# Will this change to a Trainium2 kernel pass its check?

The kernel runs 3 model parts in a row (eva02, sana, gemma270) on the 8 cores of one Trainium2 chip. It is written with Tile and Bass and kept as a source tree under src/, which a build step joins into one file. The check builds it, runs it in the instruction-level simulator with the race detector on, and compares the outputs with a reference. The source before the change passes.

## The change

~~~diff
--- a/src/common/exchange.py
+++ b/src/common/exchange.py
@@ -1,27 +1,31 @@
 from concourse import mybir
 from concourse.replica_groups import get_cc_xor_peer_info
 from src.common.ops import GROUPS
-NAMES = ("h0", "h1", "h2", "h3", "mix", "h_mlp", "stats", "part", "states", "h2_s", "part_s", "tokens", "x2", "parts", "y0", "y1")
+NAMES = ("h0", "h1", "h2", "h3", "mix", "h_mlp", "stats", "part", "states", "h2_s", "part_s", "tokens", "x2", "parts", "y0", "y1", "sent")
 PAIR_INC = 16
 class Exchange:
     def __init__(self, tc, cc):
         self.tc, self.cc, self.sem = tc, cc, dict(zip(NAMES, cc.sems))
     def gather(self, name, out, in_, pattern="R p f -> S p R f", block=False):
-        inc = self.cc.remote_dma_broadcast_einops(out, in_, remote_sem=self.sem[name], repeat=pattern)
-        self.cc.wait_inc(self.sem[name], inc, acquire=[out], block_collective=block)
+        self._broadcast(name, out, in_, block, repeat=pattern)
     def swap(self, name, out, in_, pattern="R P S F -> S P R F", block=False):
-        inc = self.cc.remote_dma_broadcast_einops(out, in_, remote_sem=self.sem[name], rearrange=pattern)
+        self._broadcast(name, out, in_, block, rearrange=pattern)
+    def _broadcast(self, name, out, in_, block, **how):
+        inc = self.cc.remote_dma_broadcast_einops(out, in_, remote_sem=self.sem[name], local_sem=self.sem["sent"], **how)
+        self.cc.wait_inc(self.sem["sent"], self.tc.nc.gpsimd.remote_dma_broadcast_local_sem_inc, acquire_for_writing=[in_], block_collective=True)
         self.cc.wait_inc(self.sem[name], inc, acquire=[out], block_collective=block)
     def _arms(self):
         for arm in self.tc.SwitchCoreId([mybir.EngineType.Pool]):
             core = arm.logical % 128
             yield core % 8, lambda x, arm=arm, core=core: get_cc_xor_peer_info(core, x, node_id_4=arm.node_id_4)
-    def _send(self, name, out, in_, peer):
-        self.cc.remote_dma(out, in_, remote_sem=self.sem[name], pid=peer.peer_pid, routing_id=peer.peer_routing_id, dma_engine_mask=peer.peer_dma_mask)
-    def to_partner(self, name, out, in_, block=False):
+    def _send(self, name, out, in_, peer, **how):
+        self.cc.remote_dma(out, in_, remote_sem=self.sem[name], pid=peer.peer_pid, routing_id=peer.peer_routing_id, dma_engine_mask=peer.peer_dma_mask, **how)
+    def to_partner(self, name, out, in_):
         for _, route in self._arms():
-            self._send(name, out, in_, route(1))
-        self.cc.wait_inc(self.sem[name], PAIR_INC, acquire=[out], block_collective=block)
+            peer = route(1)
+            self._send(name, out, in_, peer, local_sem=self.sem["sent"])
+            self.cc.wait_inc(self.sem["sent"], bin(peer.peer_dma_mask).count("1"), acquire_for_writing=[in_], block_collective=True)
+        self.cc.wait_inc(self.sem[name], PAIR_INC, acquire=[out])
     def to_first(self, name, slot, in_):
         for rank, route in self._arms():
             if rank:
~~~

## Review

The diff rewrites gather, swap and to_partner in src/common/exchange.py around one shared semaphore named sent. What does the whole file look like before the change, including to_first and the methods after the hunk, and which of them send without a local semaphore?

~~~text
$ cat -n src/common/exchange.py | sed -n '1,60p'
1	from concourse import mybir
2	from concourse.replica_groups import get_cc_xor_peer_info
3	from src.common.ops import GROUPS
4	NAMES = ("h0", "h1", "h2", "h3", "mix", "h_mlp", "stats", "part", "states", "h2_s", "part_s", "tokens", "x2", "parts", "y0", "y1")
5	PAIR_INC = 16
6	class Exchange:
7	    def __init__(self, tc, cc):
8	        self.tc, self.cc, self.sem = tc, cc, dict(zip(NAMES, cc.sems))
9	    def gather(self, name, out, in_, pattern="R p f -> S p R f", block=False):
10	        inc = self.cc.remote_dma_broadcast_einops(out, in_, remote_sem=self.sem[name], repeat=pattern)
11	        self.cc.wait_inc(self.sem[name], inc, acquire=[out], block_collective=block)
12	    def swap(self, name, out, in_, pattern="R P S F -> S P R F", block=False):
13	        inc = self.cc.remote_dma_broadcast_einops(out, in_, remote_sem=self.sem[name], rearrange=pattern)
14	        self.cc.wait_inc(self.sem[name], inc, acquire=[out], block_collective=block)
15	    def _arms(self):
16	        for arm in self.tc.SwitchCoreId([mybir.EngineType.Pool]):
17	            core = arm.logical % 128
18	            yield core % 8, lambda x, arm=arm, core=core: get_cc_xor_peer_info(core, x, node_id_4=arm.node_id_4)
19	    def _send(self, name, out, in_, peer):
20	        self.cc.remote_dma(out, in_, remote_sem=self.sem[name], pid=peer.peer_pid, routing_id=peer.peer_routing_id, dma_engine_mask=peer.peer_dma_mask)
21	    def to_partner(self, name, out, in_, block=False):
22	        for _, route in self._arms():
23	            self._send(name, out, in_, route(1))
24	        self.cc.wait_inc(self.sem[name], PAIR_INC, acquire=[out], block_collective=block)
25	    def to_first(self, name, slot, in_):
26	        for rank, route in self._arms():
27	            if rank:
28	                self._send(name, slot(rank), in_, route(rank))
29	    def on_first(self, name, out):
30	        for rank, route in self._arms():
31	            if rank == 0:
32	                core = route.__defaults__[1]
33	                total = sum(bin(get_cc_xor_peer_info(core + r, r).peer_dma_mask).count("1") for r in range(1, 8))
34	                self.cc.wait_inc(self.sem[name], total, acquire=[out])
35	                yield core
36	def buffers(t):
37	    return [t[n][:] for n in ("b0", "b1", "b2", "b3", "own", "h2T_par", "stat_par", "part_in", "every", "h2T_s_par", "part_s_in", "x_in", "x2_all", "parts")]
38	def opened(tc, t, rows):
39	    return tc.collective(replica_groups=GROUPS, shared_outs=buffers(t) + [r[:, :] for r in rows], sems=len(NAMES))
~~~

Lines 9-24 wait on the remote semaphore alone and block only by the caller's flag; line 39 opens the collective with len(NAMES) semaphores, so the change asks for one more. Lines 27-28 send without a local semaphore. Following the methods in the diff: which calls in src/ use gather, swap, to_partner, to_first, block or wait_inc?

~~~text
$ grep -rnE '\.gather\(|\.swap\(|to_partner\(|to_first\(|on_first\(|block=|wait_inc|opened\(|Exchange\(|local_sem|acquire_for_writing|collective' src
src/sana/layer.py:26:    ex.gather("states", t["every"][:], t["state"][:])
src/sana/layer.py:89:    ex.swap("tokens", t["x_in"][:], t["hand"][:].rearrange("p s k b -> p s (k b)"), block=True)
src/schedule.py:40:    with exchange.opened(env.tc, t, [y0.rows, y1.rows]) as cc:
src/schedule.py:41:        ex = exchange.Exchange(env.tc, cc)
src/schedule.py:45:        ex.to_partner("h2_s", t["h2T_s_par"][:], t["h2T_s"][:])
src/schedule.py:47:        ex.to_partner("part_s", t["part_s_in"][:], t["part_s"][:])
src/common/outputs.py:8:        ex.to_first(self.name, lambda rank: self.rows[slot(rank) * 128:slot(rank) * 128 + 128, :], self.tile[:, 0:self.width])
src/common/outputs.py:11:        for _ in ex.on_first(self.name, self.rows[:, :]):
src/common/exchange.py:9:    def gather(self, name, out, in_, pattern="R p f -> S p R f", block=False):
src/common/exchange.py:11:        self.cc.wait_inc(self.sem[name], inc, acquire=[out], block_collective=block)
src/common/exchange.py:12:    def swap(self, name, out, in_, pattern="R P S F -> S P R F", block=False):
src/common/exchange.py:14:        self.cc.wait_inc(self.sem[name], inc, acquire=[out], block_collective=block)
src/common/exchange.py:21:    def to_partner(self, name, out, in_, block=False):
src/common/exchange.py:24:        self.cc.wait_inc(self.sem[name], PAIR_INC, acquire=[out], block_collective=block)
src/common/exchange.py:25:    def to_first(self, name, slot, in_):
src/common/exchange.py:29:    def on_first(self, name, out):
src/common/exchange.py:34:                self.cc.wait_inc(self.sem[name], total, acquire=[out])
src/common/exchange.py:38:def opened(tc, t, rows):
src/common/exchange.py:39:    return tc.collective(replica_groups=GROUPS, shared_outs=buffers(t) + [r[:, :] for r in rows], sems=len(NAMES))
src/gemma270/layer.py:17:    ex.gather("x2", t["x2_all"][:], t["x2_g"][:].rearrange("p k b -> p (k b)"))
src/gemma270/layer.py:25:    ex.gather("parts", t["parts"][:], t["part"][:])
src/eva02/layer.py:7:        ex.to_partner(f"h{i}", t[f"b{i}"][:], t[f"a{i}"][:])
src/eva02/layer.py:10:    ex.swap("mix", t["own"][:], t["mix"][:])
src/eva02/layer.py:14:    ex.to_partner("h_mlp", t["h2T_par"][:], t["h2T"][:])
src/eva02/layer.py:18:    ex.to_partner("stats", t["stat_par"][:], t["stat"][:])
src/eva02/layer.py:22:    ex.to_partner("part", t["part_in"][:], t["part_out"][:])
~~~

From the names wait_inc, acquire_for_writing and local_sem in the diff: where in lib/concourse are they defined, and where is block_collective or the local increment of a broadcast handled?

~~~text
$ grep -rnE 'acquire_for_writing|remote_dma_broadcast_local_sem_inc|block_collective|def wait_inc|def collective\(|def remote_dma' lib/concourse
(library or docs, not printed)
~~~

lib/concourse/tile.py lines 607-806 hold the collective's contract and wait_inc, and lib/concourse/open_sends.py line 656 holds a refusal; in src/, eva02, sana, gemma270 and schedule.py all send. From those hits: what does tile.py say of a local semaphore shared by several sends, and of a wait inside or outside a core arm?

~~~text
$ cat -n lib/concourse/tile.py | sed -n '600,679p'
(library or docs, not printed)
~~~

The grep placed wait_inc at lib/concourse/tile.py line 727 and its blocking form at lines 746-806. From acquire_for_writing and block_collective in the diff: which writers does the wait hold, and where does the wait execute?

~~~text
$ cat -n lib/concourse/tile.py | sed -n '727,806p'
(library or docs, not printed)
~~~

The grep over src/ showed schedule.py line 40 opening the collective and lines 45 and 47 sending to the partner. From those hits: in what order do the branches issue their sends?

~~~text
$ cat -n src/schedule.py | sed -n '1,70p'
1	from src.common import exchange
2	from src.common.outputs import Gathered
3	from src.eva02 import layer as eva02_layer
4	from src.eva02 import loads as eva02_loads
5	from src.eva02 import plan as eva02_plan
6	from src.gemma270 import layer as gemma_layer
7	from src.gemma270 import loads as gemma_loads
8	from src.gemma270 import plan as gemma_plan
9	from src.sana import layer as sana_layer
10	from src.sana import loads as sana_loads
11	from src.sana import plan as sana_plan
12	def add_loads(env):
13	    e, s, g = (lambda n: env.ins["eva02_" + n]), (lambda n: env.ins["sana_" + n]), (lambda n: env.ins["gemma270_" + n])
14	    eva, sana, st = eva02_loads.loads(e), sana_loads.loads(s), env.stream
15	    st.add(eva[:1])
16	    st.fence("start")
17	    st.add(eva[1:10])
18	    st.add(gemma_loads.keys(g, 0))
19	    st.add(eva[10:])
20	    st.fence("h_mlp")
21	    st.add(gemma_loads.keys(g, 1))
22	    st.add(sana[:5])
23	    st.fence("stats")
24	    st.add(sana[5:7])
25	    st.fence("part")
26	    st.add(sana[7:13])
27	    st.fence("states")
28	    st.add(sana[13:14])
29	    st.add(gemma_loads.keys(g, 2))
30	    st.add(sana[14:17])
31	    st.add(gemma_loads.keys(g, 3))
32	    st.add(sana[17:19])
33	    st.fence("h2_s")
34	    st.add(sana[19:])
35	    st.add(gemma_loads.weights(g))
36	def run(env, outs):
37	    add_loads(env)
38	    t = env.arena.place_all(eva02_plan.PLAN | sana_plan.PLAN | gemma_plan.plan())
39	    y0, y1 = (Gathered(env, f"y{i}", t[n], w, outs[i]) for i, (n, w) in enumerate((("y", 1024), ("y1", 1152))))
40	    with exchange.opened(env.tc, t, [y0.rows, y1.rows]) as cc:
41	        ex = exchange.Exchange(env.tc, cc)
42	        sana_layer.enter_section(env, t, ex, eva02_layer.run(env, t, ex))
43	        up = sana_layer.attention_section(env, t, ex)
44	        y0.send(ex)
45	        ex.to_partner("h2_s", t["h2T_s_par"][:], t["h2T_s"][:])
46	        down = sana_layer.up_section(env, t, ex, up)
47	        ex.to_partner("part_s", t["part_s_in"][:], t["part_s"][:])
48	        y0.store(ex)
49	        sana_layer.down_section(env, t, ex, down)
50	        y1.send(ex)
51	        y1.store(ex)
52	        gemma_layer.attention_section(env, t, ex)
53	        gemma_layer.mlp_sections(env, t, ex, outs[2])
~~~

tile.py 632-667 answers with several rules for a local slot, among them that the sending arm also announces the increment and that Pool executes a wait for the sends ahead of the next REBASE; acquire_for_writing in wait_inc holds this core's later writes of the named source. schedule.py 42-53 gives the order of sections. Hazards opened: source bytes overwritten by neighbours, Pool blocking, sent counts. Which tiles does eva02 send, and what follows the sends?

~~~text
$ cat -n src/eva02/layer.py | sed -n '1,60p'
1	from src.eva02 import attention, gate, hidden, mlp_in, own_norm
2	def run(env, t, ex):
3	    section, g = env.lanes.section, lambda n: env.ins["eva02_" + n]
4	    with section("e_norm") as s:
5	        own_norm.run(env, s, t, g)
6	    for i in range(4):
7	        ex.to_partner(f"h{i}", t[f"b{i}"][:], t[f"a{i}"][:])
8	    with section("e_attention") as s:
9	        attention.run(env, s, t)
10	    ex.swap("mix", t["own"][:], t["mix"][:])
11	    env.stream.settle()
12	    with section("e_out") as s:
13	        loads = mlp_in.run(env, s, t)
14	    ex.to_partner("h_mlp", t["h2T_par"][:], t["h2T"][:])
15	    env.stream.settle()
16	    with section("e_gate") as s:
17	        gate.rest(env, s, t, loads)
18	    ex.to_partner("stats", t["stat_par"][:], t["stat"][:])
19	    env.stream.settle()
20	    with section("e_down") as s:
21	        loads = hidden.down_partner(env, s, t)
22	    ex.to_partner("part", t["part_in"][:], t["part_out"][:])
23	    env.stream.settle()
24	    return loads
~~~

schedule.py line 38 places every tile from eva02_plan.PLAN, sana_plan.PLAN and gemma_plan.plan() in one arena. From that line: which sources and receive buffers does eva02_plan.PLAN place, and at which offsets?

~~~text
$ cat -n src/eva02/plan.py | sed -n '1,60p'
1	from src.common.ops import BF16, F32
2	PLAN = {
3	    "trig": ([128, 2, 1024], BF16, "work", 0),
4	    "expand": ([128, 2, 1024], BF16, "work", 4096),
5	    "angles": ([128, 2, 8, 32], BF16, "work", 8192),
6	    "raw": ([128, 3, 1024], BF16, "work", 9216),
7	    "x4": ([128, 4, 1024], BF16, "work", 15360),
8	    "xh": ([128, 2, 1024], BF16, "work", 9216),
9	    "w_gain": ([128, 3, 8, 128], BF16, "work", 23552),
10	    "turn_a": ([128, 2, 512], F32, "work", 15360),
11	    "turn_b": ([128, 2, 512], F32, "work", 19456),
12	    "probs": ([128, 6, 2, 512], BF16, "work", 23552),
13	    "recip": ([128, 512], F32, "work", 35840),
14	    "x_own": ([128, 1024], BF16, "work", 39936),
15	    "xh_m": ([128, 1024], BF16, "work", 37888),
16	    "bias": ([128, 3], F32, "work", 44032),
17	    "bias16": ([128, 8], BF16, "work", 44064),
18	    "x2": ([128, 1024], F32, "work", 0),
19	    "h2T": ([128, 8, 128], BF16, "land", 17472),
20	    "silu": ([128, 3, 448], BF16, "work", 6144),
21	    "hid": ([128, 2, 1344], BF16, "work", 8832),
22	    "hidT": ([128, 2, 11, 128], BF16, "work", 14208),
23	    "y": ([128, 1152], BF16, "work", 19840),
24	    "part_out": ([128, 1024], BF16, "work", 37888),
25	    "stat": ([128, 2, 18], F32, "consts", 5952),
26	    "stat_all": ([128, 2, 2, 18], F32, "consts", 6112),
27	    "own": ([128, 8, 128], BF16, "land", 0),
28	    "h2T_par": ([128, 8, 128], BF16, "land", 2048),
29	    "part_in": ([128, 1024], BF16, "land", 4096),
30	    "stat_par": ([128, 2, 18], F32, "land", 6144),
31	    "val": ([128, 8, 128], BF16, "cache", 18432),
32	    "qk": ([128, 2, 1024], BF16, "cache", 20480),
33	    "m_row": ([128, 1024], BF16, "cache", 24576),
34	    "mix": ([128, 8, 128], BF16, "cache", 26624),
35	    "max_part": ([128, 8, 2, 2], F32, "cache", 28672),
36	    "max_neg": ([128, 2, 8], BF16, "cache", 28800),
37	    "max_t": ([128, 4, 2], F32, "cache", 28864),
38	}
39	PLAN |= {f"{h}{i}": ([128, 8, 128], BF16, "cache", 8192 * n + 2048 * i) for n, h in enumerate("ab") for i in range(4)}
~~~

eva02/plan.py places mix at cache 26624, h2T at land 17472, part_out at work 37888 and stat at consts 5952; layer.py 11-23 calls env.stream.settle after the sends of lines 10, 14, 18 and 22. Open: source bytes written again, a refusal of 17 semaphores (line 39), Pool blocking. From place_all, settle and sems: where in src/ are the arena and the stream, and what semaphore ring is asked for?

~~~text
$ grep -rnE 'TileContext|[^.]sem[a-z_]*=|def (place_all|place|settle|fence|add|_[a-z]+)\(self|alloc_tile|tile_pool|\.tile\(|gpsimd|\.wait_|dma_start|scheduler' src
src/sana/enter.py:80:    s.pool.sig(nc.gpsimd.memset(t["vv"][:, :, 32:33], 1.0))
src/sana/enter.py:81:    s.pool.sig(nc.gpsimd.memset(t["bd"][:], 0.0))
src/common/rowbias.py:11:            queue.dma_start(out=self.tile[p:p + 1, at:at + n], in_=vec[:].unsqueeze(0)).then_inc(self.landed, 16)
src/common/rowbias.py:13:        s.pe.wait_dma(self.landed, 16 * len(self.entries))
src/common/outputs.py:12:            nc.gpsimd.dma_start(out=self.out[0:128, :], in_=self.tile[:, 0:self.width])
src/common/outputs.py:13:            nc.gpsimd.dma_start(out=self.out[128:1024, :], in_=self.rows[128:1024, :])
src/common/arena.py:14:    def place(self, name, shape, dtype, region, at):
src/common/arena.py:21:    def place_all(self, plan):
src/common/stream.py:13:    def add(self, loads):
src/common/stream.py:15:    def fence(self, name):
src/common/stream.py:34:            self.nc.sync.wait_ge(after[0].sem, after[1])
src/common/stream.py:42:                    self.nc.sync.wait_ge(lane.sem, count)
src/common/stream.py:45:                self.nc.sync.dma_start(out=pick(view), in_=src).then_inc(self.filled[n % SLOTS], 16)
src/common/stream.py:57:        s.pe.wait_dma(self.filled[n % SLOTS], self.target[n])
src/common/stream.py:64:    def settle(self):
src/common/lanes.py:12:            self.eng.wait_ge(other.sem, n)
src/common/lanes.py:14:        self.eng.wait_ge(sem, n)
src/common/lanes.py:18:            Lane(e, s) for e, s in zip((nc.tensor, nc.scalar, nc.vector, nc.gpsimd), sems)
src/common/consts.py:21:        queue.dma_start(out=self.full[:], in_=self.nc.inline_tensor(tables(), name="tables")[:, :, :]).then_inc(self.landed, 16)
src/common/consts.py:34:        s.dve.wait_dma(self.landed, 16)
src/common/vectors.py:14:            queue.wait_ge(s.dve.sem, s.dve.sig(self.nc.vector.memset(self.rows[:], 0.0)))
src/common/vectors.py:19:                queue.dma_start(out=self.rows[at:at + full, :], in_=vec[0:full * 128].rearrange("(k p) -> k p", p=128)).then_inc(self.landed, 16)
src/common/vectors.py:22:                queue.dma_start(out=self.rows[at + full:at + full + 1, :], in_=vec[vec.shape[0] - 128:].unsqueeze(0)).then_inc(self.landed, 16)
src/common/vectors.py:25:                queue.dma_start(out=self.rows[at + full:at + full + 1, 0:vec.shape[0] % 128], in_=vec[full * 128:].unsqueeze(0)).then_inc(self.landed, 16)
src/common/vectors.py:29:        s.pe.wait_dma(self.landed, self.total)
src/common/exchange.py:10:        inc = self.cc.remote_dma_broadcast_einops(out, in_, remote_sem=self.sem[name], repeat=pattern)
src/common/exchange.py:11:        self.cc.wait_inc(self.sem[name], inc, acquire=[out], block_collective=block)
src/common/exchange.py:13:        inc = self.cc.remote_dma_broadcast_einops(out, in_, remote_sem=self.sem[name], rearrange=pattern)
src/common/exchange.py:14:        self.cc.wait_inc(self.sem[name], inc, acquire=[out], block_collective=block)
src/common/exchange.py:15:    def _arms(self):
src/common/exchange.py:19:    def _send(self, name, out, in_, peer):
src/common/exchange.py:20:        self.cc.remote_dma(out, in_, remote_sem=self.sem[name], pid=peer.peer_pid, routing_id=peer.peer_routing_id, dma_engine_mask=peer.peer_dma_mask)
src/common/exchange.py:24:        self.cc.wait_inc(self.sem[name], PAIR_INC, acquire=[out], block_collective=block)
src/common/exchange.py:34:                self.cc.wait_inc(self.sem[name], total, acquire=[out])
src/common/exchange.py:39:    return tc.collective(replica_groups=GROUPS, shared_outs=buffers(t) + [r[:, :] for r in rows], sems=len(NAMES))
src/gemma270/hand.py:15:    n = s.pool.sig(nc.gpsimd.tensor_scalar(out=one, in0=one, scalar1=1.0, scalar2=None, op0=ADD))
src/gemma270/hand.py:16:    mul = lambda out, a, b, k=1.0: s.pool.sig(nc.gpsimd.tensor_scalar(out=out, in0=a, scalar1=b, scalar2=k, op0=MULT, op1=MULT))
src/gemma270/hand.py:27:        s.pool.sig(nc.gpsimd.tensor_scalar(out=t["mask"][:, 4 * b:4 * b + 4], in0=col, scalar1=MASK, scalar2=-MASK, op0=MULT, op1=ADD))
src/gemma270/hand.py:28:    n = s.pool.sig(nc.gpsimd.memset(t["k_new"][:], 0.0))
src/gemma270/layer.py:5:        s.pe.wait_dma(env.sem("values"), 16 * cache.VALUE_PARTS)
(59 lines in all)
~~~

src/common/exchange.py line 39 asks for sems=len(NAMES), which the change takes from 16 to 17 names by adding sent. From that line: where does lib/concourse/tile.py fix the size of the ring of collective semaphores, and what is the limit on sems?

~~~text
$ grep -rnE '[Cc]ollective_sem|COLLECTIVE_SEM|sems:? ?(int|<=|>|<)|num_sems|ring of collective|len\(.*ring|_hold_writers|def remote_dma\(|local_sem' lib/concourse/tile.py
(library or docs, not printed)
~~~

src/ gives stream.py line 45 (loads on sync), outputs.py lines 12-13 (stores on gpsimd) and arena.py 14-21, without a line that asks for a ring; lib/concourse/tile.py line 54 imports NUM_COLLECTIVE_SEM_LANES from tile_scheduler_rust. From that name: what value does it have, and where is the request for seventeen slots compared with it?

~~~text
$ grep -rnE 'NUM_COLLECTIVE_SEM_LANES|max_collective_sems|take_collective_sem|collective semaphores' lib/concourse
(library or docs, not printed)
~~~

The value of NUM_COLLECTIVE_SEM_LANES was not shown: the stub says int, tile.py 2038-2042 says the ring grows on demand up to it, so the seventeenth slot stays open. layer.py calls settle after sends, and stream.py line 45 loads on sync. Do these loads lie over sent sources, and what do settle and the fences wait for?

~~~text
$ cat -n src/common/stream.py | sed -n '1,75p'
1	from src.common.arena import BF16, SLOTS, SLOT
2	class Load:
3	    def __init__(self, shape, parts):
4	        self.shape, self.parts = shape, parts
5	class Stream:
6	    def __init__(self, tc, arena):
7	        self.nc, self.arena = tc.nc, arena
8	        self.filled = [tc.alloc_semaphore(f"filled{i}") for i in range(SLOTS)]
9	        self.level = [0] * SLOTS
10	        self.slots = [arena.place(f"slot{i}", [128, SLOT // 2], BF16, "ring", i * SLOT) for i in range(SLOTS)]
11	        self.fences = {}
12	        self.loads, self.issued, self.taken, self.credit, self.target = [], 0, 0, {}, {}
13	    def add(self, loads):
14	        self.loads += loads
15	    def fence(self, name):
16	        self.fences[name] = len(self.loads)
17	    def lift(self, name, s, lane, count):
18	        del self.fences[name]
19	        self.pump(s, after=(lane, count))
20	    def slot(self, n):
21	        return self.slots[n % SLOTS]
22	    def view(self, n):
23	        shape = self.loads[n].shape
24	        size = 1
25	        for d in shape:
26	            size *= d
27	        flat = self.slot(n)[:, 0:size]
28	        if len(shape) == 1:
29	            return flat
30	        names = " ".join("abc"[:len(shape)])
31	        return flat.rearrange(f"p ({names}) -> p {names}", **dict(zip("abc", shape)))
32	    def pump(self, s, upto=None, after=None):
33	        if after:
34	            self.nc.sync.wait_ge(after[0].sem, after[1])
35	        while self.issued < min([upto or len(self.loads), len(self.loads), *self.fences.values()]):
36	            n = self.issued
37	            if n >= SLOTS:
38	                if n - SLOTS not in self.credit:
39	                    return
40	                lane, count = self.credit[n - SLOTS]
41	                if lane is not None:
42	                    self.nc.sync.wait_ge(lane.sem, count)
43	            view = self.view(n)
44	            for pick, src in self.loads[n].parts:
45	                self.nc.sync.dma_start(out=pick(view), in_=src).then_inc(self.filled[n % SLOTS], 16)
46	                self.level[n % SLOTS] += 16
47	            self.target[n] = self.level[n % SLOTS]
48	            s.hold(s.pe, max(s.pe.n, 1), self.slot(n))
49	            self.issued += 1
50	    def peek(self, n):
51	        return self.view(n)
52	    def landed(self, n):
53	        return self.filled[n % SLOTS], self.target[n]
54	    def take(self, s):
55	        n = self.taken
56	        self.taken += 1
57	        s.pe.wait_dma(self.filled[n % SLOTS], self.target[n])
58	        s.late.append((self.slot(n), lambda: n in self.credit))
59	        return n, self.view(n)
60	    def give(self, s, n, count):
61	        self.credit[n] = (s.pe, count)
62	        s.hold(s.pe, count, self.slot(n))
63	        self.pump(s)
64	    def settle(self):
65	        self.credit = {n: (None, 0) for n in self.credit}
66	def by_rows(src, k0, k1, pick=lambda v: v, cols=None, step=1):
67	    src = src[:, :] if cols is None else src[:, cols]
68	    out = []
69	    for k in range(k0, k1, step):
70	        n = min(step, k1 - k)
71	        part = src[k * 128:(k + n) * 128, :].rearrange("(k p) c -> p k c", k=n)
72	        out.append((lambda v, a=k - k0, b=k - k0 + n: pick(v)[:, a:b], part))
73	    return out
~~~

stream.py line 10 puts load slots in region ring, apart from the work, land, cache and consts of eva02/plan.py; settle (64-65) only resets credits; fences hold back issue (35), and pump waits on lane counts (34 and 42). The question now: does the changed kernel run through with matching outputs?

## Verdict

1. The change gives gather, swap and to_partner the local semaphore sent. Previously Tile's own DMA-complete semaphore guarded each source (tile.py 632-635); the remote wait at exchange.py 11, 14 and 24 announced arrivals.
2. Source overwrite: with local_sem Tile tracks no completion. Now each wait on sent names in_ in acquire_for_writing, so later local writers wait (tile.py 742-745). This matches the contract at 643-648. The stream's loads lie in region ring (stream.py 10), apart from the eva02 sources in cache, land, work and consts (eva02/plan.py). Arena tracking and the sana and gemma270 plans were not read: open, low weight.
3. Shared count: Pool executes the wait after each send, and the token holds later sends behind it (tile.py 746-749). The next send's increments therefore cannot make up an earlier count. to_first keeps Tile's semaphore (exchange.py 27-28).
4. Deadlock: the wait counts this core's own sends, already issued; it precedes the arrival wait and needs no later send. settle resets credits and waits for nothing (stream.py 64-65).
5. REBASE: SwitchCoreId itself adds none (tile.py 662-664), and each wait on sent executes. The text around open_sends.py 656 was not read: open, low weight.
6. Refusal: NAMES grows from 16 to 17. The ring grows on demand up to NUM_COLLECTIVE_SEM_LANES (tile.py 2038-2042), whose value was not shown. This open risk weighs most; likely it fits.
7. Likely the kernel passes.

Forecast: passes.

## The check

~~~text
tile_stack_eva02_sana_gemma270.py: 47 modules, 1925 lines
Relative error of output 0 in the simulator: 4.780e-03
Relative error of output 1 in the simulator: 4.270e-03
Relative error of output 2 in the simulator: 5.740e-03
1 passed
~~~

## What the pass rests on

The run passed with relative errors of 4.780e-03, 4.270e-03 and 5.740e-03. acquire_for_writing in exchange.py guards the sources once Tile no longer tracks the sends. From the regions in eva02/plan.py: which tiles of the other plans lie in cache, land or consts over mix, h2T, stat or the a tiles?

~~~text
$ grep -rnE '"(cache|land|consts)", ' src
src/sana/plan.py:18:    "every": ([128, 8, 297], BF16, "land", 6336),
src/sana/plan.py:19:    "h2T_s_par": ([128, 9, 128], BF16, "land", 11104),
src/sana/plan.py:20:    "part_s_in": ([128, 1152], BF16, "land", 13408),
src/common/norm.py:3:    p = lambda n, w, o: arena.place(f"{name}_{n}", [128, w], F32, "consts", at + o)
src/common/consts.py:13:        self.full = arena.place("tables_f", [128, 2, 128], F32, "consts", 0)
src/common/consts.py:14:        self.half = arena.place("tables_b", [128, 3, 128], BF16, "consts", 1024)
src/common/consts.py:15:        self.small = arena.place("small", [128, 8], F32, "consts", 1792)
src/common/consts.py:17:        self.first = arena.place("first_rows", [128, 128], BF16, "consts", 6400)
src/common/vectors.py:9:        self.rows = arena.place(name + "_rows", [128, 128], BF16, "consts", at + 512)
src/common/vectors.py:10:        self.cols = arena.place(name + "_cols", [128, 128], F32, "consts", at)
src/gemma270/plan.py:15:    out = {"KT": ([128, 2, 2, 2176], BF16, "cache", 17408), "V": ([128, 2, 17, 256], BF16, "cache", 0),
src/gemma270/plan.py:16:           "x_in": ([128, 8, 10], BF16, "land", 15712), "x2_all": ([128, 8, 10], F32, "land", 15872), "parts": ([128, 8, 80], BF16, "land", 16192)}
src/eva02/plan.py:19:    "h2T": ([128, 8, 128], BF16, "land", 17472),
src/eva02/plan.py:25:    "stat": ([128, 2, 18], F32, "consts", 5952),
src/eva02/plan.py:26:    "stat_all": ([128, 2, 2, 18], F32, "consts", 6112),
src/eva02/plan.py:27:    "own": ([128, 8, 128], BF16, "land", 0),
src/eva02/plan.py:28:    "h2T_par": ([128, 8, 128], BF16, "land", 2048),
src/eva02/plan.py:29:    "part_in": ([128, 1024], BF16, "land", 4096),
src/eva02/plan.py:30:    "stat_par": ([128, 2, 18], F32, "land", 6144),
src/eva02/plan.py:31:    "val": ([128, 8, 128], BF16, "cache", 18432),
src/eva02/plan.py:32:    "qk": ([128, 2, 1024], BF16, "cache", 20480),
src/eva02/plan.py:33:    "m_row": ([128, 1024], BF16, "cache", 24576),
src/eva02/plan.py:34:    "mix": ([128, 8, 128], BF16, "cache", 26624),
src/eva02/plan.py:35:    "max_part": ([128, 8, 2, 2], F32, "cache", 28672),
src/eva02/plan.py:36:    "max_neg": ([128, 2, 8], BF16, "cache", 28800),
src/eva02/plan.py:37:    "max_t": ([128, 4, 2], F32, "cache", 28864),
src/eva02/plan.py:39:PLAN |= {f"{h}{i}": ([128, 8, 128], BF16, "cache", 8192 * n + 2048 * i) for n, h in enumerate("ab") for i in range(4)}
~~~

The passing run leaves the writers that follow each send to be named; part_out lies at work 37888 and two of the sana sources go out at schedule.py 45 and 47. From those lines: which sana tiles lie in work, and at which offsets, so that a later tile over a sent source can be found?

~~~text
$ grep -rnE '"work", ' src/sana
src/sana/plan.py:3:    "xh_s": ([128, 1152], BF16, "work", 0),
src/sana/plan.py:4:    "state": ([128, 297], BF16, "work", 2304),
src/sana/plan.py:5:    "rden": ([128, 3, 12], F32, "work", 2912),
src/sana/plan.py:6:    "hT_s": ([128, 9, 128], BF16, "work", 4096),
src/sana/plan.py:7:    "kk": ([128, 1152], BF16, "work", 6400),
src/sana/plan.py:8:    "vv": ([128, 36, 33], BF16, "work", 8704),
src/sana/plan.py:9:    "mix_s": ([128, 1152], BF16, "work", 11104),
src/sana/plan.py:10:    "mixT": ([128, 9, 128], BF16, "work", 13408),
src/sana/plan.py:11:    "bd": ([128, 9, 132], BF16, "work", 15712),
src/sana/plan.py:12:    "qT": ([128, 9, 128], BF16, "work", 22144),
src/sana/plan.py:13:    "x3": ([128, 1152], F32, "work", 26752),
src/sana/plan.py:14:    "hidT_s": ([128, 2, 12, 128], BF16, "work", 31360),
src/sana/plan.py:15:    "h2T_s": ([128, 9, 128], BF16, "work", 37888),
src/sana/plan.py:16:    "part_s": ([128, 1152], BF16, "work", 11104),
src/sana/plan.py:17:    "y1": ([128, 1152], BF16, "work", 22144),
~~~

gemma270/plan.py line 15 lays V at cache 0 and KT at cache 17408, over a0 to a3 and mix; sana/plan.py lays h2T_s at work 37888, where part_out was. From V and KT: which code writes them, on which queue, and after which section or exchange?

~~~text
$ grep -rnE 't\["(V|KT)"\]|cache\.(values|load|keys|V)|VALUE_PARTS|import.*cache|env\.sem\(|def section|tile_critical|def (run|rest|enter_section|attention_section|values)\(' src
src/sana/layer.py:2:from src.gemma270 import cache, hand
src/sana/layer.py:23:def enter_section(env, t, ex, loads):
src/sana/layer.py:28:def attention_section(env, t, ex):
src/sana/enter.py:6:from src.gemma270 import cache, hand
src/sana/enter.py:75:def run(env, s, t, loads):
src/schedule.py:36:def run(env, outs):
src/common/lanes.py:42:    def section(self, name):
src/common/lanes.py:46:        with self.tc.tile_critical(name=name, done=done):
src/gemma270/layer.py:1:from src.gemma270 import attend, cache, leave, mlp, project
src/gemma270/layer.py:2:def attention_section(env, t, ex):
src/gemma270/layer.py:5:        s.pe.wait_dma(env.sem("values"), 16 * cache.VALUE_PARTS)
src/gemma270/project.py:34:def values(env, s, t, loads):
src/gemma270/cache.py:2:VALUE_PARTS = 6
src/gemma270/cache.py:10:            nc.sync.dma_start(out=t["V"][:, b, tiles], in_=src[:, tiles]).then_inc(env.sem("values"), 16)
src/gemma270/cache.py:11:    s.uses(t["V"])
src/gemma270/cache.py:19:        s.uses(t["KT"])
src/gemma270/cache.py:29:        dst, src = self.t["KT"][:, self.b, j, a * 128:z * 128], ar.bank16(bank)[:, 0:(z - a) * 128]
src/gemma270/attend.py:11:                nc.tensor.matmul(ps[:, b, i], t["KT"][:, b, j, i * 128:i * 128 + 128], t["q_T"][:, :, j, b], start=False, stop=False)
src/gemma270/attend.py:54:                nc.tensor.matmul(ps[:, b, j], t["V"][:, b, i, half], t["p_T"][:, b, i, :], start=i == 0, stop=False)
src/eva02/layer.py:2:def run(env, t, ex):
src/eva02/project.py:48:    def values(self, ch, bank, free):
src/eva02/gate.py:50:def rest(env, s, t, loads):
src/eva02/attention.py:6:from src.gemma270 import cache
src/eva02/attention.py:7:def run(env, s, t):
src/eva02/attention.py:38:    cache.load_values(env, s, t, s.pe, pr.last)
src/eva02/hidden.py:5:from src.gemma270 import cache
src/eva02/own_norm.py:9:    x = lambda q, i: q.dma_start(out=t["x4"][:, i], in_=g("x")[i * 128:i * 128 + 128, :]).then_inc(env.sem(f"x{i}"), 16)
src/eva02/own_norm.py:22:            nc.gpsimd.dma_start(out=t["angles"][:, i, part * 4:part * 4 + 4], in_=src).then_inc(env.sem("angles"), 16)
src/eva02/own_norm.py:25:    nc.sync.dma_start(out=t["x_own"][:], in_=g("x")[bass.ds(pid // 2 * 128, 128), :]).then_inc(env.sem("x_own"), 16)
src/eva02/own_norm.py:29:def run(env, s, t, g):
src/eva02/own_norm.py:36:        s.dve.wait_dma(env.sem(f"x{i}"), 16)
src/eva02/own_norm.py:96:    s.pool.wait_dma(env.sem("angles"), 64)
src/eva02/mlp_in.py:10:    s.pe.wait_dma(env.sem("x_own"), 16)
src/eva02/mlp_in.py:42:def run(env, s, t):
~~~

cache.py line 10 loads V with sync DMAs, attention.py line 38 calls it inside e_attention, after the h sends of layer.py 6-7, and V lies over a0 to a3. From lanes.py 42-46: what does entering a section bring?

~~~text
$ cat -n src/common/lanes.py | sed -n '1,80p'
1	from contextlib import contextmanager
2	class Lane:
3	    def __init__(self, eng, sem):
4	        self.eng, self.sem, self.n, self.seen = eng, sem, 0, {}
5	    def sig(self, inst):
6	        inst.then_inc(self.sem, 1)
7	        self.n += 1
8	        return self.n
9	    def wait(self, other, n):
10	        if n > self.seen.get(id(other), 0):
11	            self.seen[id(other)] = n
12	            self.eng.wait_ge(other.sem, n)
13	    def wait_dma(self, sem, n):
14	        self.eng.wait_ge(sem, n)
15	class Section:
16	    def __init__(self, nc, sems):
17	        self.pe, self.act, self.dve, self.pool = (
18	            Lane(e, s) for e, s in zip((nc.tensor, nc.scalar, nc.vector, nc.gpsimd), sems)
19	        )
20	        self.done, self.all, self.late, self.norm_read = {}, [], [], {}
21	    def hold(self, lane, n, *tensors):
22	        self.done.setdefault((lane.sem, n), []).extend(t[:] for t in tensors)
23	    def hold_all(self, waits, *tensors):
24	        for w in waits:
25	            self.hold(*w, *tensors)
26	    def uses(self, *tensors):
27	        self.all.extend(tensors)
28	    def close(self):
29	        for tensor, given in self.late:
30	            if not given():
31	                self.hold(self.pe, self.pe.n, tensor)
32	        lanes = [x for x in (self.pe, self.act, self.dve, self.pool) if x.n]
33	        for x in lanes:
34	            self.hold(x, x.n, *self.all)
35	        return self.done
36	class Lanes:
37	    def __init__(self, tc):
38	        self.tc = tc
39	        self.sets = [[tc.alloc_semaphore(f"{e}{i}") for e in ("pe", "act", "dve", "pool")] for i in range(2)]
40	        self.turn = 0
41	    @contextmanager
42	    def section(self, name):
43	        s = Section(self.tc.nc, self.sets[self.turn])
44	        self.turn ^= 1
45	        done = {}
46	        with self.tc.tile_critical(name=name, done=done):
47	            yield s
48	            done.update(s.close())
~~~

cache.py line 10 writes V with sync DMAs, and cache.py line 11 declares the use. From tile_critical at lanes.py line 46: which lines of lib/concourse/tile.py say how the engines enter a critical section?

~~~text
$ grep -rnE critical lib/concourse/tile.py
(library or docs, not printed)
~~~

lanes.py 46 opens each section as tile_critical and line 33-34 adds declared uses; the last grep did not show how engines enter it. V, loaded on sync in e_attention, covers a0 to a3. The question: does acquire_for_writing in to_partner carry that order, or does Pool's executed wait suffice without it?

In to_partner, acquire_for_writing=[in_] ties later local writes of a source to the local semaphore sent. Tile tracks no completion of a send that names local_sem. V at cache 0 covers a0 to a3, which eva02/layer.py 6-7 sends; the sync DMAs of cache.py line 10 write V inside e_attention. The waits for arrivals in b0 to b3 count the partner's sends, not this core's reads. Without the argument Pool still waits, but likely nothing orders the sync DMAs behind these reads, and the race detector should report a RaceCondition on cache.

~~~diff
--- a/src/common/exchange.py
+++ b/src/common/exchange.py
@@ -24,7 +24,7 @@
         for _, route in self._arms():
             peer = route(1)
             self._send(name, out, in_, peer, local_sem=self.sem["sent"])
-            self.cc.wait_inc(self.sem["sent"], bin(peer.peer_dma_mask).count("1"), acquire_for_writing=[in_], block_collective=True)
+            self.cc.wait_inc(self.sem["sent"], bin(peer.peer_dma_mask).count("1"), block_collective=True)
         self.cc.wait_inc(self.sem[name], PAIR_INC, acquire=[out])
     def to_first(self, name, slot, in_):
         for rank, route in self._arms():
~~~

The check likely fails with a data race: a RaceCondition between a sync DMA write of V and the read of one of a0 to a3 by the send to the partner. The build itself likely succeeds.

~~~text
tile_stack_eva02_sana_gemma270.py: 47 modules, 1925 lines
Relative error of output 0 in the simulator: 4.780e-03
Relative error of output 1 in the simulator: 4.270e-03
Relative error of output 2 in the simulator: 5.740e-03
1 passed
~~~

acquire_for_writing in to_partner is not the sole carrier of the order, since the kernel passes without it; likely Pool's executed wait, or the entry of e_attention behind Pool, orders the V loads. The question now: does the kernel still pass when the whole sent wait of to_partner goes, so that neither Pool nor later writers wait for the source reads?

The wait on sent in to_partner is what tells this core that its sends have read their sources, through Pool's execution and through acquire_for_writing alike. Without the whole wait, a send with local_sem is followed by nothing that counts its completion before e_attention; the sync DMAs of V at cache 0 then overwrite a0 to a3 with no order against the reads. The race detector should raise RaceCondition. The later swap of mix would also wait on a count that the h sends can already meet.

~~~diff
--- a/src/common/exchange.py
+++ b/src/common/exchange.py
@@ -24,7 +24,6 @@
         for _, route in self._arms():
             peer = route(1)
             self._send(name, out, in_, peer, local_sem=self.sem["sent"])
-            self.cc.wait_inc(self.sem["sent"], bin(peer.peer_dma_mask).count("1"), acquire_for_writing=[in_], block_collective=True)
         self.cc.wait_inc(self.sem[name], PAIR_INC, acquire=[out])
     def to_first(self, name, slot, in_):
         for rank, route in self._arms():
~~~

The build likely succeeds and the run fails with a data race: RaceCondition between a sync DMA write of V and a send's read of a0 to a3, before the mix swap's wait on sent is judged.

~~~text
tile_stack_eva02_sana_gemma270.py: 47 modules, 1924 lines
E   concourse.bass_interp.WorkerRaceCondition: Worker process crashed during simulation: 1 (exit code 1), 2 (exit code 1), 3 (exit code 1), 4 (exit code 1), 5 (exit code 1), 6 (exit code 1), 7 (exit code 1), 8 (exit code 1)
E   Worker 1 raised bass_rust.RaceCondition: Single-core race (core 0)
E   WRITE(timed_kernel/V_202) without proper synchronization with prior op READ(timed_kernel/a0_175) that updates collective_16_88 to 16, but this WRITE only waited on collective_16_88 >= 0. The prior op reads the source of core 0's remote-DMA group 1: 0 of 1 directions arrived. Both are SDMA packets (numbered per (queue, engine) ring, over the whole run, in the order their producers registered them): prior is packets on hostgen queue block 1 (after this core's REBASE #1) engines 0,1,2,3,4,5,6,7,8,9,10,11,12,13,14,15 (#1 on engine 0); current is packets on HWDGE queue of SP (qSPDynamicHW) engines 0,1,2,3,4,5,6,7,8,9,10,11,12,13,14,15 (#79 on engine 0): different DMA queues, and nothing but a waited semaphore orders packets across queues. Remedy: wait the earlier DMA's semaphore before issuing the later one.
E   Prior Instruction I-469 :  PL RemoteDMAHostgenTriggerAnt wait:S[monotonic_255]>=R[Pool_monotonic_255_cnt] out=[dt.bfloat16@timed_kernel/b0_179_set:[[1024, 128], [1, 1024]]] in=[dt.bfloat16@timed_kernel/a0_175_set:[[1024, 128], [1, 1024]]] local_sem_update=SyncUpdate(sync_type='semaphore', id=144, ant_name='collective_16_88', update_mode='sem-add-imm', update_value=16, update_reg=None) dma_engine_masks=[65535] alu_ops=[0] n_srcs=[1] n_dsts=[1] dst_core_ids=[5] dst_routing_ids=[0] dst_write_sems=[128] dst_write_sem_names=['collective_0_88'] src_core_ids=[256] src_read_sems=[256] src_read_sem_names=['']  layer=timed_kernel
E   Current Instruction I-2862 :  SP DMACopy wait:S[DMAHOSTGEN0_88]>=16 out=[dt.bfloat16@timed_kernel/V_202_set:[[8704, 128], [1, 1536]]] in=[dt.bfloat16@gemma270_v_past_set:[[4352, 128], [1, 1536]]] queue=qSPDynamicHW mode=Copy oob_is_err=True cce_op=AluOpType.bypass single_packet=False ant_dge_precooked=True  update:S[values]+=16 layer=timed_kernel
E   Prior READ AP: PhysicalAccessPattern(ap=[[1024, 128], [1, 1024]], offset=0, dtype=dt.bfloat16, dynamic_ap_info=None, memref='timed_kernel/a0_175', memsetref='timed_kernel/a0_175_set', shape_register=None, bass_ap=None)
E   Current WRITE AP: PhysicalAccessPattern(ap=[[8704, 128], [1, 1536]], offset=0, dtype=dt.bfloat16, dynamic_ap_info=None, memref='timed_kernel/V_202', memsetref='timed_kernel/V_202_set', shape_register=None, bass_ap=None)
E   Shadow view of prior READ:77
E   Shadow view of current WRITE:579
E   Prior Instruction Traceback:
E     File "test_sim_stack_eva02_sana_gemma270.py", line 1161, in test_tile_stack_eva02_sana_gemma270
E       _rtest()
E     File "test_sim_stack_eva02_sana_gemma270.py", line 867, in test_tile_stack_eva02_sana_gemma270
E       _ret = tile_stack_eva02_sana_gemma270_kernel(tc, ins, outs)
E     File "src/main.py:17, in tile_stack_eva02_sana_gemma270_kernel
E       schedule__run(common_env__Env(tc, common_arena__Arena(tc.nc, ctx), ins), outs)
E     File "src/schedule.py:42, in schedule__run
E       sana_layer__enter_section(env, t, ex, eva02_layer__run(env, t, ex))
E     File "src/eva02/layer.py:7, in eva02_layer__run
E       ex.to_partner(f"h{i}", t[f"b{i}"][:], t[f"a{i}"][:])
E     File "src/common/exchange.py:26, in to_partner
E       self._send(name, out, in_, peer, local_sem=self.sem["sent"])
E     File "src/common/exchange.py:22, in _send
E       self.cc.remote_dma(out, in_, remote_sem=self.sem[name], pid=peer.peer_pid, routing_id=peer.peer_routing_id, dma_engine_mask=peer.peer_dma_mask, **how)
E     File "concourse/tile.py", line 1128, in remote_dma
E   Current Instruction Traceback:
E     File "test_sim_stack_eva02_sana_gemma270.py", line 1161, in test_tile_stack_eva02_sana_gemma270
E       _rtest()
E     File "test_sim_stack_eva02_sana_gemma270.py", line 867, in test_tile_stack_eva02_sana_gemma270
E       _ret = tile_stack_eva02_sana_gemma270_kernel(tc, ins, outs)
E     File "src/main.py:17, in tile_stack_eva02_sana_gemma270_kernel
E       schedule__run(common_env__Env(tc, common_arena__Arena(tc.nc, ctx), ins), outs)
E     File "src/schedule.py:42, in schedule__run
E       sana_layer__enter_section(env, t, ex, eva02_layer__run(env, t, ex))
E     File "src/eva02/layer.py:9, in eva02_layer__run
E       eva02_attention__run(env, s, t)
E     File "src/eva02/attention.py:38, in eva02_attention__run
E       gemma270_cache__load_values(env, s, t, s.pe, pr.last)
E     File "src/gemma270/cache.py:10, in gemma270_cache__load_values
E       nc.sync.dma_start(out=t["V"][:, b, tiles], in_=src[:, tiles]).then_inc(env.sem("values"), 16)
E   caused by RuntimeError: in instruction I-2862: OpDebugInfo(OpDebugInfoData { op_name: None, tensorizer_id: None, filename: Some("tile_stack_eva02_sana_gemma270.py"), lineno: Some(595), bass_funcname: Some("gemma270_cache__load_values"), kernel_name: Some("test_tile_stack_eva02_sana_gemma270:timed_kernel"), 
E   (The other workers' errors are in this exception's `raised`, and on stderr.)
1 failed
~~~

## Why

In src/common/exchange.py the wait on sent in to_partner waits for this core's own partner sends. src/eva02/layer.py line 7 sends a0 to a3 before e_attention, where src/gemma270/cache.py line 10 loads V over them by sync DMAs. With that wait deleted, RaceCondition named the write of V against the send's read of a0: of collective_16_88, the write had waited only for >= 0. The runs do not isolate how Pool's wait orders the sync DMAs, whether acquire_for_writing alone would suffice, or the waits in gather and swap.

The first try slipped in expecting nothing else to order these DMAs: without acquire_for_writing, but with block_collective=True, the kernel passed.

In these runs partner sends on sent with Pool's wait passed; those on sent without it raced at V.

Read before the verdict: src/common/exchange.py:1-60, lib/concourse/tile.py:600-679, lib/concourse/tile.py:727-806, src/schedule.py:1-70, src/eva02/layer.py:1-60, src/eva02/plan.py:1-60, src/common/stream.py:1-75.
